# Will this change to a Trainium2 kernel pass its check?

The kernel runs 3 model parts in a row (gemma, jetmoe, whisper) on the 8 cores of one Trainium2 chip. It is written with Tile and Bass and kept as a source tree under src/, which a build step joins into one file. The check builds it, runs it in the instruction-level simulator with the race detector on, and compares the outputs with a reference. The source before the change passes.

## The change

~~~diff
--- a/src/jetmoe/body.py
+++ b/src/jetmoe/body.py
@@ -83,28 +83,27 @@
     down_pieces(k, p, numbers)
     return first
 def rows_section(k, p):
-    groups, end = [g for i in AHEAD for g in BATCHES[i]], COMPLETE[0] + 1
+    groups, (first, second) = (0, 1), COMPLETE[:2]
     with section(k.tc, "rows") as done:
         p.down.spent = p.spent
-        count = take_pieces(k, p, done, range(START, end))
+        count = take_pieces(k, p, done, range(START, first + 2))
+        turn_windows(k, p, 0)
+        count = take_pieces(k, p, done, range(first + 2, second + 1), count)
         k.nc.tensor.wait_ge(p.upped, N_BANKS)
         shared_down_products(k, p, 0)
-        shared_down_products(k, p, 1)
-        for g in groups:
-            turn_windows(k, p, g)
-        shared_down_products(k, p, 2)
-        shared_down_products(k, p, 3)
-        k.nc.tensor.wait_ge(p.rows[groups[0]], 2)
-        take_pieces(k, p, done, range(end, end + 1), count)
+        turn_windows(k, p, 1)
+        for b in range(1, TB):
+            shared_down_products(k, p, b)
+        k.nc.tensor.wait_ge(p.rows[0], 2)
+        take_pieces(k, p, done, range(second + 1, second + 2), count)
         p.settle(lambda: add_nothing(k))
         for which in (DVE, ACT):
             for g in groups:
                 cut_windows(k, p, g, which)
-            if which == ACT:
-                take_shared_rows(k, p, (0, 1))
-            for g in groups:
+                if (g, which) == (1, ACT):
+                    take_shared_rows(k, p, (0,))
                 copy_rows(k, p, g, which)
-        take_shared_rows(k, p, (2, 3))
+        take_shared_rows(k, p, range(1, TB))
         for i in AHEAD:
             done(p.rows[BATCHES[i][-1]], 2, k.y_send[i])
         shared = [shared_down_bank(k, b) for b in range(2)]
@@ -155,7 +154,7 @@
     shared_rows_exchange(k)
     k.ex_hidden.to_root(k.beside, everyone=True)
     between()
-    pieces_section(k, p, range(COMPLETE[0] + 2, SUMS_AT))
+    pieces_section(k, p, range(COMPLETE[1] + 2, SUMS_AT))
     for i in AHEAD:
         for g in BATCHES[i]:
             start_sums(k, g)
--- a/src/jetmoe/config.py
+++ b/src/jetmoe/config.py
@@ -27,9 +27,9 @@
 BATCHES = ((0,), (1,), (2, 3))
 AHEAD, LAST = (0, 1), 2
 IN_SBUF = (2, 4, 6)
-DOWN = [(r, 2, 0, 10) for r in range(0, 22, 2)] + [(r, min(5, 22 - r), 10, 6) for r in range(0, 22, 5)]
-COMPLETE = (10, 10, 15, 15)
-SUMS_AT = 13
+DOWN = [(r, min(rows, NF - r), col, cols) for col, cols, rows in ((0, 6, 5), (6, 4, 8), (10, 6, 5)) for r in range(0, NF, rows)]
+COMPLETE = (4, 7, 12, 12)
+SUMS_AT = 10
 SEND_BEHIND = 2 * N_PIECES + COMPLETE[0] + 1
 FSJ = FSL // 16
 HALVES = ((0, 6), (6, FSJ))
~~~

## Review

The diff reshapes DOWN, COMPLETE and SUMS_AT in config.py and reorders the section called rows in body.py. Which waits, counts and helper calls surround rows_section, and which functions use COMPLETE and SUMS_AT there?

~~~text
$ cat -n src/jetmoe/body.py | sed -n '40,119p'
40	    if step == TB - 1:
41	        k.hidden = shared_gather_send(k, 0)
42	def last_tile(k):
43	    order = """
44	        squares:3 transpose:3 gather:3 half:3:0:dve norms:3:4 half:3:1:dve turn:2 products:3 gathered prepare_scales
45	    """
46	    play(k, order, STAGES)
47	    k.hidden += shared_gather_send(k, 1)
48	def connect_hidden(k):
49	    k.hidden_tiles()
50	    landings = [tile for _, _, landing in k.beside for tile in landing]
51	    sends = len(HALVES) * len(HIDDEN) + len(k.beside)
52	    k.ex_hidden = open_exchange(k, [k.hs_all, *landings], sends, 1, "b", patient=False)
53	def connect(k, following):
54	    k.received_tiles(following)
55	    remote = [k.s_recv, *k.y_recv, k.following]
56	    k.ex = open_exchange(k, remote, SENDS, 1, "a", patient=False)
57	def shared_expert(k):
58	    play(k, "load_slots", STAGES)
59	def gate_up_section(k, p):
60	    nc = k.nc
61	    with section(k.tc, "gate_up") as done:
62	        k.shape_reg = nc.tensor.shape_register(0)
63	        nc.tensor.move_shape([k.shape_reg], [[(1, k.n_slots)]])
64	        shared_activate(k, TB - 1, p)
65	        gate_projection(k, p)
66	        activate_gate(k, p)
67	        up_projection(k, p)
68	        multiply_up(k, p)
69	        used = [k.hsT[-1], k.hs_last, k.sg_last, k.rstd, k.c.ident, k.rs_wide, k.pick, k.slot_rstd]
70	        done(p.tile3, 4, *used, k.hid, *k.bank, *k.ring.read())
71	        done(p.upped, N_BANKS, k.sg, k.hT)
72	def down_start_section(k, p):
73	    with section(k.tc, "down_start") as done:
74	        p.down = Reader(k.ring, k.nc.tensor, p, 2 * N_PIECES, len(DOWN), P)
75	        down_pieces(k, p, range(START), p.begun)
76	        summing = [k.bank[b] for b, (first, _) in enumerate(DOWN_BANKS) if first < DOWN[0][3]]
77	        done(p.begun, 1, k.hid, *summing, *k.ring.read())
78	def take_pieces(k, p, done, numbers, first=1):
79	    for n in numbers:
80	        if not k.ring.has_later(2 * N_PIECES + n):
81	            done(p.spent, first, k.ring.slots[(2 * N_PIECES + n) % k.ring.n])
82	            first += 1
83	    down_pieces(k, p, numbers)
84	    return first
85	def rows_section(k, p):
86	    groups, end = [g for i in AHEAD for g in BATCHES[i]], COMPLETE[0] + 1
87	    with section(k.tc, "rows") as done:
88	        p.down.spent = p.spent
89	        count = take_pieces(k, p, done, range(START, end))
90	        k.nc.tensor.wait_ge(p.upped, N_BANKS)
91	        shared_down_products(k, p, 0)
92	        shared_down_products(k, p, 1)
93	        for g in groups:
94	            turn_windows(k, p, g)
95	        shared_down_products(k, p, 2)
96	        shared_down_products(k, p, 3)
97	        k.nc.tensor.wait_ge(p.rows[groups[0]], 2)
98	        take_pieces(k, p, done, range(end, end + 1), count)
99	        p.settle(lambda: add_nothing(k))
100	        for which in (DVE, ACT):
101	            for g in groups:
102	                cut_windows(k, p, g, which)
103	            if which == ACT:
104	                take_shared_rows(k, p, (0, 1))
105	            for g in groups:
106	                copy_rows(k, p, g, which)
107	        take_shared_rows(k, p, (2, 3))
108	        for i in AHEAD:
109	            done(p.rows[BATCHES[i][-1]], 2, k.y_send[i])
110	        shared = [shared_down_bank(k, b) for b in range(2)]
111	        done(p.sent, TB, k.s_send, k.hs_all, k.wsd, *shared)
112	        done(p.rows[groups[-1]], 2, k.yw, k.c.ident, k.c.zeros, k.hid, *k.bank[:-2])
113	        k.nc.gpsimd.wait_ge(k.ring.freed, SEND_BEHIND)
114	def pieces_section(k, p, numbers):
115	    with section(k.tc, f"pieces{numbers[0]}") as done:
116	        count = take_pieces(k, p, done, numbers)
117	        p.settle(lambda: add_nothing(k))
118	        done(p.spent, count - 1, k.hid, k.c.zeros, *(k.bank[b] for b in LAST_BANKS))
119	def last_section(k, p):
~~~

The lines show a wait on p.upped before the shared products, a wait on p.rows of the first group before the last piece, done calls with p.begun, p.spent, p.sent and p.rows, and line 76 choosing banks by DOWN[0][3]; besides line 86, no user of COMPLETE or SUMS_AT stands there. Where across src are these names, the DOWN lists, START and the helpers set and read?

~~~text
$ grep -rnE '\bDOWN\b|COMPLETE|SUMS_AT|\bSTART\b|DOWN_BANKS|LAST_BANKS|SEND_BEHIND|def (down_pieces|turn_windows|cut_windows|copy_rows|take_shared_rows|shared_down_products|shared_down_bank|add_nothing|settle|section|has_later)\b' src
src/jetmoe/down.py:5:from src.jetmoe.config import CAP, COMPLETE, DOWN, GROUPS, NF, N_GROUPS, PER_BANK, STRIDE, WIN, in_batch
src/jetmoe/down.py:6:from src.jetmoe.plan import CUT_BANKS, DOWN_BANKS, LAST_BANKS, TURN_BANKS
src/jetmoe/down.py:9:    return Sums(k.bank, DOWN_BANKS, CAP, STRIDE)
src/jetmoe/down.py:11:    _, rows, col, cols = DOWN[n]
src/jetmoe/down.py:12:    groups = [GROUPS[g] for g in range(N_GROUPS) if COMPLETE[g] == n]
src/jetmoe/down.py:15:def down_pieces(k, p, pieces, *begun):
src/jetmoe/down.py:18:        row, _, col, cols = DOWN[n]
src/jetmoe/down.py:20:        ends = {sum(GROUPS[g]) - 1: p.full[g] for g in range(N_GROUPS) if COMPLETE[g] == n}
src/jetmoe/down.py:24:            if n <= COMPLETE[0] and need > seen:
src/jetmoe/down.py:31:def add_nothing(k):
src/jetmoe/down.py:32:    place = k.bank[LAST_BANKS[0]][:, PER_BANK * STRIDE : PER_BANK * STRIDE + 1]
src/jetmoe/down.py:34:def cut_windows(k, p, g, which):
src/jetmoe/down.py:38:    at, n = DOWN_BANKS[b]
src/jetmoe/down.py:44:def turn_windows(k, p, g):
src/jetmoe/down.py:55:def copy_rows(k, p, g, which):
src/jetmoe/body.py:8:    AHEAD, BATCHES, COMPLETE, DOWN, E, HALVES, HIDDEN, LAST, N_GROUPS, N_PIECES, SEND_BEHIND, SENDS, START, SUMS_AT, TB,
src/jetmoe/body.py:16:from src.jetmoe.plan import CUT_BANKS, DOWN_BANKS, LAST_BANKS, LATE, TURN_BANKS
src/jetmoe/body.py:74:        p.down = Reader(k.ring, k.nc.tensor, p, 2 * N_PIECES, len(DOWN), P)
src/jetmoe/body.py:75:        down_pieces(k, p, range(START), p.begun)
src/jetmoe/body.py:76:        summing = [k.bank[b] for b, (first, _) in enumerate(DOWN_BANKS) if first < DOWN[0][3]]
src/jetmoe/body.py:86:    groups, end = [g for i in AHEAD for g in BATCHES[i]], COMPLETE[0] + 1
src/jetmoe/body.py:89:        count = take_pieces(k, p, done, range(START, end))
src/jetmoe/body.py:113:        k.nc.gpsimd.wait_ge(k.ring.freed, SEND_BEHIND)
src/jetmoe/body.py:118:        done(p.spent, count - 1, k.hid, k.c.zeros, *(k.bank[b] for b in LAST_BANKS))
src/jetmoe/body.py:121:        take_pieces(k, p, done, range(SUMS_AT, len(DOWN)))
src/jetmoe/body.py:158:    pieces_section(k, p, range(COMPLETE[0] + 2, SUMS_AT))
src/jetmoe/config.py:23:START = 3
src/jetmoe/config.py:30:DOWN = [(r, 2, 0, 10) for r in range(0, 22, 2)] + [(r, min(5, 22 - r), 10, 6) for r in range(0, 22, 5)]
src/jetmoe/config.py:31:COMPLETE = (10, 10, 15, 15)
src/jetmoe/config.py:32:SUMS_AT = 13
src/jetmoe/config.py:33:SEND_BEHIND = 2 * N_PIECES + COMPLETE[0] + 1
src/jetmoe/shared.py:52:def shared_down_bank(k, b):
src/jetmoe/shared.py:56:def shared_down_products(k, p, b):
src/jetmoe/shared.py:65:def take_shared_rows(k, p, tiles):
src/jetmoe/plan.py:46:DOWN_BANKS = ((0, 3), (3, 3), (6, 2), (8, 2), (10, 3), (13, 3))
src/jetmoe/plan.py:50:LAST_BANKS = (4, 5)
src/jetmoe/loads.py:6:from src.jetmoe.config import DOWN, DSL, E, FSJ, FSL, ND, N_PIECES, OWN, PIECE, ROWS, TB
src/jetmoe/loads.py:29:    return pieces + [Piece(v[:, r : r + nr, c * P : (c + nc) * P], (nr, nc * P)) for r, nr, c, nc in DOWN]
src/common/sync.py:16:def section(tc, name, after=None):
src/common/sync.py:53:    def settle(self, issue):
(44 lines in all)
~~~

The grep shows down.py using COMPLETE and DOWN in its helpers, DOWN_BANKS at plan.py line 46, START as 3 and loads.py line 29 building pieces from DOWN. Line 24 of down.py tests COMPLETE[0] on a wait. What do down_pieces, cut_windows, turn_windows and copy_rows wait on, write and increment?

~~~text
$ cat -n src/jetmoe/down.py | sed -n '1,75p'
1	import concourse.bass as bass
2	from src.common.hw import ACT, BF16, DVE, N_CORES, P, engine, ts
3	from src.common.products import take
4	from src.common.ring import Sums
5	from src.jetmoe.config import CAP, COMPLETE, DOWN, GROUPS, NF, N_GROUPS, PER_BANK, STRIDE, WIN, in_batch
6	from src.jetmoe.plan import CUT_BANKS, DOWN_BANKS, LAST_BANKS, TURN_BANKS
7	from src.jetmoe.routed import slots_matmul
8	def down_sums(k):
9	    return Sums(k.bank, DOWN_BANKS, CAP, STRIDE)
10	def down_order(n):
11	    _, rows, col, cols = DOWN[n]
12	    groups = [GROUPS[g] for g in range(N_GROUPS) if COMPLETE[g] == n]
13	    spans = [range(first - col, first - col + count) for first, count in groups] or [range(cols)]
14	    return [(a, c) for span in spans for a in range(rows) for c in span]
15	def down_pieces(k, p, pieces, *begun):
16	    seen, sums = 0, down_sums(k)
17	    for n in pieces:
18	        row, _, col, cols = DOWN[n]
19	        piece = p.down.piece(n)
20	        ends = {sum(GROUPS[g]) - 1: p.full[g] for g in range(N_GROUPS) if COMPLETE[g] == n}
21	        for a, c in down_order(n):
22	            fb, blk = row + a, col + c
23	            need = max(sums.find(blk)[0], fb // PER_BANK) + 1
24	            if n <= COMPLETE[0] and need > seen:
25	                k.nc.tensor.wait_ge(p.upped, need)
26	                seen = need
27	            w, start, last = piece[:, ts(a * cols + c, P)], fb == 0 and sums.opens(blk), fb == NF - 1
28	            mm = slots_matmul(k, sums[blk], w, k.hid[:, fb, :], fb == 0, start=start, stop=last)
29	            p.down.took(n, mm, *begun, *([ends[blk]] if last and blk in ends else ()))
30	            begun = ()
31	def add_nothing(k):
32	    place = k.bank[LAST_BANKS[0]][:, PER_BANK * STRIDE : PER_BANK * STRIDE + 1]
33	    return k.nc.tensor.matmul(place, k.c.zeros[:, 0:P], k.c.zero_columns(1), start=False, stop=False, skip_group_check=True)
34	def cut_windows(k, p, g, which):
35	    if which not in CUT_BANKS[g]:
36	        return
37	    b, sums = CUT_BANKS[g][which], down_sums(k)
38	    at, n = DOWN_BANKS[b]
39	    engine(k.nc, which).wait_ge(p.full[g], 1)
40	    for c in range(N_CORES):
41	        src = sums.all_of(b)[:, :, bass.ds(k.start_of[c], WIN)].rearrange("p a (u r) -> p a u r", u=2)
42	        last = take(k.nc, which, k.yw[:, at : at + n, :, c, :], src)
43	    last.then_inc(p.cut[g], 1)
44	def turn_windows(k, p, g):
45	    nc = k.nc
46	    first, n = GROUPS[g]
47	    nc.tensor.wait_ge(p.cut[g], len(CUT_BANKS[g]))
48	    if g and TURN_BANKS[g] == TURN_BANKS[g - 1]:
49	        nc.tensor.wait_ge(p.rows[g - 1], 2)
50	    for u, b in enumerate(TURN_BANKS[g]):
51	        tb = k.bank[b][:].bitcast(BF16)
52	        for a in range(n):
53	            mm = nc.tensor.transpose(tb[:, ts(a, P)], k.yw[:, first + a, u].rearrange("p s r -> p (s r)"), k.c.ident[:])
54	            p(mm, *[p.turned[g]] * (a == n - 1))
55	def copy_rows(k, p, g, which):
56	    _, n = GROUPS[g]
57	    u = (DVE, ACT).index(which)
58	    engine(k.nc, which).wait_ge(p.turned[g], u + 1)
59	    i, at = in_batch(g)
60	    src, dst = k.bank[TURN_BANKS[g][u]][:].bitcast(BF16)[:, 0 : n * P], k.y_send[i][:, u, at : at + n * P]
61	    take(k.nc, which, dst, src).then_inc(p.rows[g], 1)
~~~

The earlier grep placed DOWN_BANKS at plan.py line 46 and LAST_BANKS at line 50, and body.py imports CUT_BANKS and TURN_BANKS from the same file. Which PSUM banks hold the sums, the turned windows and the cut windows, and what other memory does plan.py place beside them?

~~~text
$ cat -n src/jetmoe/plan.py | sed -n '1,70p'
1	from src.common.arena import SLOT, area
2	from src.common.hw import ACT, DVE
3	REGIONS = dict(
4	    gates=area("A", 4416, 160),
5	    small=area("H1", 0, 2 * SLOT),
6	    ws=area("D2", SLOT, 5632),
7	    ws_first=area("H2", 18688, 5632),
8	    hT=area("D0 D1", 20992, 5376),
9	    last=area("C", 2 * SLOT, 1088),
10	    more=area("C", 17536, 448),
11	    xT=area("D0 D1", 26368, 8192),
12	    hsT=area("F", 13824, 4608),
13	    hsT_last=area("D0 D1", 34560, 1536),
14	    s_send=area("D2", 2 * SLOT, 2048),
15	    hs_all=area("F", 0, 11264),
16	    next=area("F", 11264, 2560),
17	    s_recv=area("H2", 0, 4096),
18	    y_recv=area("A B", 0, 5120),
19	    y_recv_last=area("A B", 5120, 3072),
20	    near=area("E", 0, 8704),
21	    own=area("H2", 19520, 2560),
22	    own_last=area("H2", 22720, 1536),
23	    sg=area("H2", 4736, 14784),
24	    hid=area("D0 D1", 26368, 7392),
25	    yw=area("D2", SLOT, SLOT),
26	    y_send=area("D0 D1", 20992, 5120),
27	    y_send_last=area("F G", 24576, 3072),
28	    slot0=area("H1", 2 * SLOT, SLOT),
29	    slot1=area("C", 0, SLOT),
30	    slot2=area("C", SLOT, SLOT),
31	    slot3=area("D0", 0, SLOT),
32	    slot4=area("D3", 0, SLOT),
33	    slot5=area("D3", SLOT, SLOT),
34	    slot6=area("H0", 0, SLOT),
35	    slot7=area("H0", SLOT, SLOT),
36	    slot8=area("H0", 2 * SLOT, SLOT),
37	    slot9=area("D2", 0, SLOT),
38	    slot10=area("D2", SLOT, SLOT),
39	    slot11=area("E", 0, SLOT),
40	    slot12=area("D0", SLOT, SLOT),
41	    slot13=area("G", 0, SLOT),
42	    dense=area("C"),
43	    dense_w=area("H1", 2 * SLOT, SLOT),
44	)
45	BANKS = dict(route=6, weigh=7)
46	DOWN_BANKS = ((0, 3), (3, 3), (6, 2), (8, 2), (10, 3), (13, 3))
47	CUT_BANKS = ({DVE: 0, ACT: 1}, {DVE: 2, ACT: 3}, {DVE: 4}, {ACT: 5})
48	TURN_BANKS = ((4, 5), (0, 1), (2, 3), (4, 5))
49	SUM_BANKS = ({DVE: 2, ACT: 3}, {DVE: 6, ACT: 7}, {ACT: 0}, {ACT: 1})
50	LAST_BANKS = (4, 5)
51	LATE_BANKS = (0, 1)
52	LATE, KEPT = ("own", "small", "y_recv_last", "y_send_last"), ("near", "next", "own_last")
~~~

turn_windows waits on p.cut, copy_rows on p.turned; TURN_BANKS puts group 0 in banks 4 and 5, group 1 in 0 and 1; yw shares slot10's place. Open hazards: bank reuse before p.upped, yw over a live slot10, shared bank order, spent counts, and piece size. The grep placed the shared products at shared.py line 56. Which banks and waits do they use?

~~~text
$ cat -n src/jetmoe/shared.py | sed -n '18,84p'
18	        act.then_inc(p.tile3, 1)
19	        nc.vector.wait_ge(p.tile3, 1)
20	    for h, half in enumerate(HALVES):
21	        up, gate = by_block(bank[:, FSL : 2 * FSL], *half), by_block(sg[:], *half)
22	        mult = nc.vector.scalar_tensor_tensor(hs[:, 0 : half[1] - half[0], h, :], up, rs, gate, ALU.mult, ALU.mult)
23	    if p is not None:
24	        mult.then_inc(p.tile3, 1)
25	def turned_place(k, b):
26	    return k.bank[(7, 7, 0, 7)[b]][:].bitcast(BF16)[:, 0 : TURNS * P].rearrange("p (j q) -> p j q", j=TURNS)
27	def shared_turn(k, b, p=None):
28	    nc, tb, hs = k.nc, turned_place(k, b), k.hs[b] if p is None else k.hs_last
29	    if p is not None:
30	        nc.tensor.wait_ge(p.tile3, 2)
31	    both = HALVES[1][1] - HALVES[1][0]
32	    blocks = [hs[:, j].rearrange("p h i -> p (h i)") for j in range(both)] + [hs[:, j, 0, :] for j in range(both, TURNS)]
33	    turn = transpose_all(nc, k.c.ident[:], [(tb[0 : src.shape[1], j, :], src) for j, src in enumerate(blocks)])
34	    if p is not None:
35	        turn.then_inc(p.tile3, 1)
36	        nc.scalar.wait_ge(p.tile3, 3)
37	    n = next(n for n, (_, end) in enumerate(HIDDEN) if b < end)
38	    mine = k.hsT[n][:, b - HIDDEN[n][0]]
39	    take(nc, ACT, mine[0:32, 0:both], tb[0:32, 0:both])
40	    copy = take(nc, ACT, mine[0:16, both:], tb[0:16, both:])
41	    if p is not None:
42	        copy.then_inc(p.tile3, 1)
43	def shared_gather_send(k, n):
44	    tiles, mine = slice(*HIDDEN[n]), k.hsT[n]
45	    return [
46	        k.ex_hidden.everyone(
47	            k.hs_all[:, tiles, first:end, :], mine[16 * h : 16 * (h + 1), :, 0 : end - first, :],
48	            "R i b j q -> S (R i) b j q", later=True,
49	        )
50	        for h, (first, end) in enumerate(HALVES)
51	    ]
52	def shared_down_bank(k, b):
53	    return k.bank[N_BANKS - 2 + b % 2]
54	def shared_down_place(k, b):
55	    return shared_down_bank(k, b)[:, ts(b // 2, DSL)]
56	def shared_down_products(k, p, b):
57	    if b >= 2:
58	        k.nc.tensor.wait_ge(p.sent, b - 1)
59	    for j in range(FSJ):
60	        mm = k.nc.tensor.matmul(
61	            shared_down_place(k, b), k.hs_all[:, b, j, :], k.wsd[:, j, :],
62	            start=j == 0, stop=j == FSJ - 1, skip_group_check=True,
63	        )
64	        p(mm, *[p.summed] * (j == FSJ - 1))
65	def take_shared_rows(k, p, tiles):
66	    for b in tiles:
67	        k.nc.scalar.wait_ge(p.summed, b + 1)
68	        take(k.nc, ACT, k.s_send[:, b, :], shared_down_place(k, b)).then_inc(p.sent, 1)
69	def shared_rows_exchange(k):
70	    rows = k.s_recv[:].rearrange("m (r f) -> m r f", r=N_CORES)
71	    k.ex.everyone(rows, k.s_send[:], rearrange="R (S i) b f -> S (i b) R f")
~~~

The diff edits DOWN, COMPLETE and SUMS_AT in config.py, whose line 23 sets START to 3 and whose unchanged line 33 derives SEND_BEHIND from COMPLETE[0]. The pieces of 8 rows by 4 columns are new. What are GROUPS, PER_BANK, N_PIECES, CAP, NF and the ring slots?

~~~text
$ cat -n src/jetmoe/config.py | sed -n '1,60p'
1	from src.common.hw import EIGHT, N_CORES, P
2	T = 512
3	TB = T // P
4	D = 2048
5	ND = D // P
6	E = 8
7	F = 2816
8	NF = F // P
9	FS = 1408
10	FSL = FS // N_CORES
11	OWN = T // N_CORES
12	ROWS = OWN // TB
13	EPS = 1e-5
14	CAP = 168
15	WIN = 32
16	STRIDE = 170
17	PER_BANK = 3
18	UNIT = 2048
19	PIECE = 2 * UNIT
20	N_PIECES = ND * F // PIECE
21	BLOCKS_PER_PIECE = PIECE // P
22	RING = 14
23	START = 3
24	BANKWISE = 3
25	GROUPS = ((0, 6), (6, 4), (10, 3), (13, 3))
26	N_GROUPS = len(GROUPS)
27	BATCHES = ((0,), (1,), (2, 3))
28	AHEAD, LAST = (0, 1), 2
29	IN_SBUF = (2, 4, 6)
30	DOWN = [(r, 2, 0, 10) for r in range(0, 22, 2)] + [(r, min(5, 22 - r), 10, 6) for r in range(0, 22, 5)]
31	COMPLETE = (10, 10, 15, 15)
32	SUMS_AT = 13
33	SEND_BEHIND = 2 * N_PIECES + COMPLETE[0] + 1
34	FSJ = FSL // 16
35	HALVES = ((0, 6), (6, FSJ))
36	TURNS = HALVES[0][1]
37	HIDDEN = ((0, 2), (2, 3), (3, TB))
38	DSL = D // N_CORES
39	SENDS = 1 + len(BATCHES) + 2
40	def batch_columns(i):
41	    first, (last, n) = GROUPS[BATCHES[i][0]][0], GROUPS[BATCHES[i][-1]]
42	    return slice(first * P, (last + n) * P)
43	def batch_width(i):
44	    return batch_columns(i).stop - batch_columns(i).start
45	def in_batch(g):
46	    i = next(i for i, groups in enumerate(BATCHES) if g in groups)
47	    return i, GROUPS[g][0] * P - batch_columns(i).start
48	def input_shard_spec() -> dict[str, tuple]:
49	    return {
50	        "w_gate": (EIGHT, None, None),
51	        "w_up": (EIGHT, None, None),
52	        "w_down": (EIGHT, None, None),
53	        "w_sg": (None, EIGHT),
54	        "w_su": (None, EIGHT),
55	        "w_sd": (None, EIGHT),
56	    }
~~~

The body.py lines hold Reader calls with 2 * N_PIECES and k.ring.has_later, and down.py imports Sums from src/common/ring.py. The new DOWN shifts which piece fills which slot. How do the ring and Reader free slots and count freed and spent?

~~~text
$ cat -n src/common/ring.py | sed -n '1,80p'
1	from math import prod
2	from typing import NamedTuple
3	from src.common.hw import ts
4	from src.common.sync import section
5	class Piece(NamedTuple):
6	    src: object
7	    shape: tuple
8	class Ring:
9	    def __init__(self, program, n, pieces):
10	        self.tc, self.nc, sems = program.tc, program.nc, program.sems
11	        self.fed, self.freed, self.issued = sems.ring("fed", n), sems.get("freed"), sems.get("issued")
12	        self.n, self.pieces, self.slots = n, list(pieces), {}
13	        self.parts = [1] * len(self.pieces)
14	        self.used = {}
15	    def feed(self, name, numbers, after=None, parts=1):
16	        sync = self.nc.sync
17	        with section(self.tc, name, after) as done:
18	            done(self.issued, 1, *(self.slots[slot] for slot in sorted({i % self.n for i in numbers})))
19	            sync.sem_inc(self.issued, 1)
20	            for i in numbers:
21	                if i >= self.n:
22	                    sync.wait_ge(self.freed, i - self.n + 1)
23	                src, shape = self.pieces[i]
24	                dst, self.parts[i], width = self._place(i, shape), parts, shape[-1] // parts
25	                for n in range(parts):
26	                    at = (slice(None),) * len(shape) + (ts(n, width),)
27	                    sync.dma_start(out=dst[at], in_=src[at]).then_inc(self.fed[i % self.n], 16)
28	    def _place(self, i, shape):
29	        dst = self.slots[i % self.n][:, 0 : prod(shape)]
30	        return dst.rearrange("p (a d) -> p a d", a=shape[0]) if len(shape) == 2 else dst
31	    def wait(self, engine, i):
32	        engine.wait_ge(self.fed[i % self.n], 16 * sum(self.parts[i % self.n : i + 1 : self.n]))
33	    def piece(self, i):
34	        self.used[i % self.n] = self.slots[i % self.n]
35	        return self.slots[i % self.n]
36	    def read(self):
37	        used, self.used = list(self.used.values()), {}
38	        return used
39	    def has_later(self, i):
40	        return i + self.n < len(self.pieces)
41	    def last_pieces(self):
42	        return [i for i in range(len(self.pieces)) if not self.has_later(i)]
43	class Sums:
44	    def __init__(self, banks, spans, width, stride):
45	        self.banks, self.spans, self.width, self.stride = banks, spans, width, stride
46	    def find(self, n):
47	        return next((b, n - first) for b, (first, count) in enumerate(self.spans) if first <= n < first + count)
48	    def opens(self, n):
49	        return self.find(n)[1] == 0
50	    def completes(self, n):
51	        b, place = self.find(n)
52	        return place == self.spans[b][1] - 1
53	    def __getitem__(self, n):
54	        b, place = self.find(n)
55	        return self.banks[b][:, place * self.stride : place * self.stride + self.width]
56	    def all_of(self, b):
57	        columns = self.banks[b][:, 0 : self.spans[b][1] * self.stride]
58	        return columns.rearrange("p (a s) -> p a s", s=self.stride)[:, :, 0 : self.width]
59	def spans(count, per_bank):
60	    return [(first, min(per_bank, count - first)) for first in range(0, count, per_bank)]
61	class Reader:
62	    def __init__(self, ring, engine, signal, first, pieces, block, spent=None):
63	        self.ring, self.engine, self.signal, self.first, self.spent = ring, engine, signal, first, spent
64	        self.left = [prod(ring.pieces[first + n].shape) // block for n in range(pieces)]
65	        self.waited = 0
66	    def piece(self, n):
67	        while self.waited <= n:
68	            self.ring.wait(self.engine, self.first + self.waited)
69	            self.waited += 1
70	        return self.ring.piece(self.first + n)
71	    def took(self, n, instruction, *sems):
72	        self.left[n] -= 1
73	        if self.left[n] == 0:
74	            sems = [*sems, self.ring.freed]
75	            if self.spent is not None and not self.ring.has_later(self.first + n):
76	                sems.append(self.spent)
77	        self.signal(instruction, *sems)
~~~

The ring lines show the place of a piece as its number modulo the ring, and took passes one instruction with a list of semaphores to self.signal; PIECE is 4096 elements, which 8 by 4 by 128 fills exactly. shared.py keeps banks N_BANKS - 2 and N_BANKS - 1. The grep placed section and settle in src/common/sync.py. How are several semaphores on one instruction spread?

~~~text
$ cat -n src/common/sync.py | sed -n '1,80p'
1	from contextlib import contextmanager
2	from concourse import mybir
3	from src.common.hw import SP, engine
4	class Semaphores:
5	    def __init__(self, tc):
6	        self.tc, self.held = tc, {}
7	    def get(self, name):
8	        if name not in self.held:
9	            self.held[name] = self.tc.alloc_semaphore(name)
10	        return self.held[name]
11	    def ring(self, name, n):
12	        return [self.get(f"{name}{i}") for i in range(n)]
13	    def engines(self, *names):
14	        return [self.get(f"by_{name}") for name in names]
15	@contextmanager
16	def section(tc, name, after=None):
17	    listed = {}
18	    def done(sem, value, *tiles):
19	        listed.setdefault((sem, value), []).extend(tile[:] for tile in tiles)
20	    with tc.tile_critical(name=name, done=listed) as inner:
21	        if after is not None:
22	            start_after(tc, inner, after)
23	        yield done
24	def start_after(tc, instruction, earlier, reason="(no reason given)"):
25	    info = mybir.DependencyInfo(mybir.DependencyClass.Sync, mybir.DependencyReason.DATA)
26	    tc.add_manual_dep(instruction, earlier.ins.name, info, reason=reason)
27	def no_wait(tc, later, earlier, reason):
28	    tc.declare_no_dep(later.ins, earlier.ins, reason=reason)
29	def shift_code(nc, nops):
30	    for which, (n, tile) in nops.items():
31	        waiter = engine(nc, which)
32	        for _ in range(n):
33	            waiter.keepalive_nop([waiter.lower_ap(tile[:])])
34	def look_back(nc, *spent, on=SP):
35	    waiter = engine(nc, on)
36	    waiter.keepalive_nop([waiter.lower_ap(tile[:]) for tile in spent])
37	def in_turn(completed, jobs, first=0):
38	    for n, (on, issue, sem) in enumerate(jobs):
39	        on.wait_ge(completed, first + n + 1)
40	        issue().then_inc(sem, 1)
41	class Signals:
42	    def __init__(self, sems, *names, **rings):
43	        self.owed = []
44	        for name in names:
45	            setattr(self, name, sems.get(name))
46	        for name, n in rings.items():
47	            setattr(self, name, sems.ring(name, n))
48	    def __call__(self, instruction, *sems):
49	        queue = [*self.owed, *sems]
50	        if queue:
51	            instruction.then_inc(queue[0], 1)
52	        self.owed = queue[1:]
53	    def settle(self, issue):
54	        while self.owed:
55	            self(issue())
~~~

take_pieces restarts its count at 1 in pieces_section, now range(9, 10). The diff's hunk near line 158 of body.py sets that range. In what order do the sections, sends and feeds follow, and where does p come from?

~~~text
$ cat -n src/jetmoe/body.py | sed -n '114,185p'
114	def pieces_section(k, p, numbers):
115	    with section(k.tc, f"pieces{numbers[0]}") as done:
116	        count = take_pieces(k, p, done, numbers)
117	        p.settle(lambda: add_nothing(k))
118	        done(p.spent, count - 1, k.hid, k.c.zeros, *(k.bank[b] for b in LAST_BANKS))
119	def last_section(k, p):
120	    with section(k.tc, "last") as done:
121	        take_pieces(k, p, done, range(SUMS_AT, len(DOWN)))
122	        for g in BATCHES[LAST]:
123	            turn_windows(k, p, g)
124	        for which in (DVE, ACT):
125	            for g in BATCHES[LAST]:
126	                cut_windows(k, p, g, which)
127	            for g in BATCHES[LAST]:
128	                copy_rows(k, p, g, which)
129	        used = {b for g in BATCHES[LAST] for b in (*CUT_BANKS[g].values(), *TURN_BANKS[g])}
130	        done(p.rows[N_GROUPS - 1], 2, k.yw, k.c.ident, k.hid, k.y_send[LAST], *(k.bank[b] for b in sorted(used)))
131	def routed_expert(k):
132	    p = k.p
133	    gate_up_section(k, p)
134	    k.ring.feed("ring_end", range(k.ring.n, len(k.ring.pieces)))
135	    with k.tc.manual_schedule():
136	        k.hidden += shared_gather_send(k, 2)
137	        load_window_starts(k)
138	        written = {DVE: k.hid, ACT: k.hsT[-1], POOL: k.rstd}
139	        shift_code(k.nc, {which: (n, written[which]) for which, n in LEAP.items()})
140	    for arrival in k.hidden:
141	        k.ex_hidden.arrive(arrival)
142	    down_start_section(k, p)
143	    k.row_tiles()
144	def overflow_check(k):
145	    flag = k.nc.values_load(k.flag[:], min_val=0, max_val=N_CORES * E + E)
146	    with k.tc.If(flag > 0):
147	        recompute_dense(k)
148	def down_and_sums(k, between):
149	    p = k.p
150	    k.ex_hidden.settle()
151	    rows_section(k, p)
152	    k.free("hs_all")
153	    k.own_tiles()
154	    k.rows = {i: send_rows(k, i) for i in AHEAD}
155	    shared_rows_exchange(k)
156	    k.ex_hidden.to_root(k.beside, everyone=True)
157	    between()
158	    pieces_section(k, p, range(COMPLETE[0] + 2, SUMS_AT))
159	    for i in AHEAD:
160	        for g in BATCHES[i]:
161	            start_sums(k, g)
162	    for i in AHEAD:
163	        finish_batch(k, i)
164	        hand_on(k, i)
165	    k.handed = k.copied
166	    k.last_rows_tile()
167	    last_section(k, p)
168	    k.free(*(f"slot{i}" for i in range(k.ring.n)))
169	    k.finished_tiles()
170	    k.ex_root = open_exchange(k, k.finished, len(BATCHES), 0, "c")
171	    for g in BATCHES[LAST]:
172	        start_sums(k, g)
173	    k.rows[LAST] = send_rows(k, LAST)
174	    k.ex_root.meet(*k.finished)
175	    k.ex.settle()
176	    overflow_check(k)
177	def finish_batch(k, i):
178	    k.ex.arrive(k.rows[i])
179	    for g in BATCHES[i]:
180	        finish_sums(k, g)
181	def finish_last(k):
182	    finish_batch(k, LAST)
183	    k.map.let_go()
184	    k.free(*LATE)
~~~

sync.py shows Signals putting one semaphore on each instruction and owing the rest; body.py lines 61 to 184 show p as k.p, ring_end fed before down_start, and the slots freed at line 168. Open: slots 7, 8 and 9 lose their later pieces, and spent counts restart. Which slots are freed where, and where are signals and upped defined?

~~~text
$ grep -rnE 'def (row_tiles|own_tiles|finished_tiles|last_rows_tile|received_tiles|hidden_tiles|free|tile|place)\b|\.free\(|Signals\(|N_BANKS\b|upped|SLOT\b =|SLOT =|ring\.feed|Ring\(|last_pieces|"slot|in REGIONS|has_later|p\.spent|ring\.freed' src
src/jetmoe/dispatch.py:44:    k.slot_rstd = k.small("slot_rstd", [P, CAP], F32)
src/jetmoe/down.py:6:from src.jetmoe.plan import CUT_BANKS, DOWN_BANKS, LAST_BANKS, TURN_BANKS
src/jetmoe/down.py:9:    return Sums(k.bank, DOWN_BANKS, CAP, STRIDE)
src/jetmoe/down.py:25:                k.nc.tensor.wait_ge(p.upped, need)
src/jetmoe/down.py:38:    at, n = DOWN_BANKS[b]
src/jetmoe/down.py:48:    if g and TURN_BANKS[g] == TURN_BANKS[g - 1]:
src/jetmoe/down.py:50:    for u, b in enumerate(TURN_BANKS[g]):
src/jetmoe/down.py:60:    src, dst = k.bank[TURN_BANKS[g][u]][:].bitcast(BF16)[:, 0 : n * P], k.y_send[i][:, u, at : at + n * P]
src/jetmoe/body.py:2:from src.common.hw import ACT, AF, DVE, N_BANKS, N_CORES, P, POOL
src/jetmoe/body.py:16:from src.jetmoe.plan import CUT_BANKS, DOWN_BANKS, LAST_BANKS, LATE, TURN_BANKS
src/jetmoe/body.py:71:        done(p.upped, N_BANKS, k.sg, k.hT)
src/jetmoe/body.py:76:        summing = [k.bank[b] for b, (first, _) in enumerate(DOWN_BANKS) if first < DOWN[0][3]]
src/jetmoe/body.py:80:        if not k.ring.has_later(2 * N_PIECES + n):
src/jetmoe/body.py:81:            done(p.spent, first, k.ring.slots[(2 * N_PIECES + n) % k.ring.n])
src/jetmoe/body.py:88:        p.down.spent = p.spent
src/jetmoe/body.py:90:        k.nc.tensor.wait_ge(p.upped, N_BANKS)
src/jetmoe/body.py:113:        k.nc.gpsimd.wait_ge(k.ring.freed, SEND_BEHIND)
src/jetmoe/body.py:118:        done(p.spent, count - 1, k.hid, k.c.zeros, *(k.bank[b] for b in LAST_BANKS))
src/jetmoe/body.py:129:        used = {b for g in BATCHES[LAST] for b in (*CUT_BANKS[g].values(), *TURN_BANKS[g])}
src/jetmoe/body.py:134:    k.ring.feed("ring_end", range(k.ring.n, len(k.ring.pieces)))
src/jetmoe/body.py:152:    k.free("hs_all")
src/jetmoe/body.py:168:    k.free(*(f"slot{i}" for i in range(k.ring.n)))
src/jetmoe/body.py:184:    k.free(*LATE)
src/jetmoe/layer.py:1:from src.common.hw import BF16, F32, N_BANKS, N_CORES, P
src/jetmoe/layer.py:18:        self.ring = Ring(program, RING, weight_pieces(self.ins))
src/jetmoe/layer.py:22:        self.ring.slots |= {i: self.tile(f"slot{i}", f"ring{i}", [P, PIECE]) for i in numbers}
src/jetmoe/layer.py:26:        self.bank = self.map.hold(range(N_BANKS), [P, 512])
src/jetmoe/layer.py:30:    def hidden_tiles(self):
src/jetmoe/layer.py:34:    def received_tiles(self, following):
src/jetmoe/layer.py:35:        self.free("gates")
src/jetmoe/layer.py:43:    def own_tiles(self):
src/jetmoe/layer.py:47:    def finished_tiles(self):
src/jetmoe/layer.py:55:        self.free("xT")
src/jetmoe/layer.py:58:    def row_tiles(self):
src/jetmoe/layer.py:59:        self.free("slot10", "hsT", "hT")
src/jetmoe/layer.py:62:    def last_rows_tile(self):
src/jetmoe/layer.py:63:        self.free("slot13")
src/jetmoe/layer.py:69:        names = ("tile3", "scales", "gated", "silu", "scaled", "upped", "filled", "begun", "summed", "sent", "spent")
src/jetmoe/overflow.py:48:    k.free("dense", "dense_w")
src/jetmoe/overflow.py:53:    def tile(name, shape, dtype=BF16, region="dense"):
(82 lines in all)
~~~

The grep lists slot10 freed in row_tiles, slot13 in last_rows_tile and the rest at body.py line 168, and layer.py line 69 names the signals; it did not show the writer of p.upped. The open points are which tiles follow slots 7, 8, 9 and 13. What do own_tiles, row_tiles, last_rows_tile and finished_tiles place and release?

~~~text
$ cat -n src/jetmoe/layer.py | sed -n '14,80p'
14	        self.ws = {}
15	        self.resume = None
16	        self.beside = []
17	        self.p = Pipeline(self)
18	        self.ring = Ring(program, RING, weight_pieces(self.ins))
19	    def small(self, name, shape, dtype=BF16):
20	        return self.tile("small", name, shape, dtype)
21	    def slots(self, *numbers):
22	        self.ring.slots |= {i: self.tile(f"slot{i}", f"ring{i}", [P, PIECE]) for i in numbers}
23	    def input_tiles(self):
24	        self.hT = self.tile("hT", "hT", [P, ND, CAP])
25	        self.xT = [self.tile("xT", f"xT{i}", [P, ND, P]) for i in range(2)]
26	        self.bank = self.map.hold(range(N_BANKS), [P, 512])
27	        self.ssq, self.rstd = self.small("ssq", [P, TB], F32), self.small("rstd", [P, TB], F32)
28	        self.sg_s = self.small("sg_s", [P, FSL], F32)
29	        self.hs = [self.tile(region, f"hs{b}", [P, TURNS, 2, 16]) for b, region in enumerate(("small", "small", "more"))]
30	    def hidden_tiles(self):
31	        regions = ("hsT", "hsT", "hsT_last")
32	        self.hsT = [self.tile(regions[n], f"hsT{n}", [P, end - first, TURNS, P]) for n, (first, end) in enumerate(HIDDEN)]
33	        self.hs_all = self.tile("hs_all", "hs_all", [P, TB, FSJ, P])
34	    def received_tiles(self, following):
35	        self.free("gates")
36	        self.following = self.tile("next", "next_x", following)
37	        tile = self.tile
38	        self.s_recv = tile("s_recv", "s_recv", [OWN, D])
39	        self.y_recv = [self.batch_tile("y_recv", i) for i in range(len(BATCHES))]
40	        self.hs_last = tile("last", "hs_last", [P, TURNS, 2, 16])
41	        self.sg_last = tile("last", "sg_last", [P, FSL], F32)
42	        self.s_send = tile("s_send", "s_send", [P, TB, DSL])
43	    def own_tiles(self):
44	        self.own = [
45	            self.tile("own_last" if i == LAST else "own", f"own{i}", [OWN, batch_width(i)]) for i in range(len(BATCHES))
46	        ]
47	    def finished_tiles(self):
48	        self.near, self.far = [], []
49	        for i, in_sbuf in enumerate(IN_SBUF):
50	            n, rows = batch_width(i), T - in_sbuf * OWN
51	            self.near.append(self.tile("near", f"near{i}", [P, in_sbuf // 2, n]))
52	            self.far.append(self.nc.dram_tensor(f"far{i}", [rows, n], BF16) if rows else None)
53	        self.finished = [*self.near, *(far[:, :] for far in self.far if far is not None)]
54	    def routed_tiles(self):
55	        self.free("xT")
56	        self.sg = self.tile("sg", "sg", [P, NF, CAP], F32)
57	        self.hid = self.tile("hid", "hid", [P, NF, CAP])
58	    def row_tiles(self):
59	        self.free("slot10", "hsT", "hT")
60	        self.yw = self.tile("yw", "yw", [P, ND, 2, N_CORES, 16])
61	        self.y_send = [self.batch_tile("y_send", i) for i in AHEAD]
62	    def last_rows_tile(self):
63	        self.free("slot13")
64	        self.y_send.append(self.batch_tile("y_send", LAST))
65	    def batch_tile(self, name, i):
66	        return self.tile(name + "_last" * (i == LAST), f"{name}{i}", [P, 2, batch_width(i)])
67	class Pipeline(Signals):
68	    def __init__(self, k):
69	        names = ("tile3", "scales", "gated", "silu", "scaled", "upped", "filled", "begun", "summed", "sent", "spent")
70	        super().__init__(k.sems, *names, **dict.fromkeys(("full", "cut", "turned", "rows"), N_GROUPS))
~~~

layer.py shows near, own, yw, y_send and the last y_send tile, and plan.py puts none of these over slots 7, 8 or 9. What stays open is the early turn of group 0 in banks 4 and 5 before the wait on N_BANKS. down.py imports slots_matmul from routed.py. Which lines there increment p.upped, in what order and after which bank reads?

~~~text
$ grep -rnE 'def |upped|filled|wait_ge|k\.bank|k\.hid|for |up_sums|multiply|scalar_tensor|tensor_tensor|tensor_mul' src/jetmoe/routed.py
10:def slots_matmul(k, out, lhsT, rhs, first, **how):
12:        out, rhs = (ap.shape_from_register(k.shape_reg) for ap in (out, rhs))
15:    def __init__(self, k, p, phase):
18:    def run(self, order, before=()):
20:        for j, f in order:
26:            self.reader.took(i, mm, *[p.filled] * (last and sums.completes(f)))
28:def hidden_sums(k):
29:    return Sums(k.bank, spans(NF, PER_BANK), CAP, STRIDE)
30:def gate_projection(k, p):
31:    last, wait = NF - 1, k.nc.tensor.wait_ge
33:    def rows(first, end, blocks):
34:        return [(j, f) for j in range(first, end) for f in blocks]
40:    slot_scales(k, p, k.bank[N_BANKS - 1][:, STRIDE : STRIDE + CAP])
44:def up_projection(k, p):
45:    wait = k.nc.tensor.wait_ge
46:    freed = {(0, PER_BANK * b): lambda b=b: wait(p.gated, b + 1) for b in range(N_BANKS)}
47:    order = [(j, f) for first, n in hidden_sums(k).spans for j in range(BANKWISE) for f in range(first, first + n)]
48:    Projection(k, p, 1).run(order + [(j, f) for j in range(BANKWISE, ND) for f in range(NF)], freed)
49:def activate_gate(k, p):
51:    def scale(dst, src):
54:    def silu(values):
56:    gates = [k.sg[:, first : first + n, :] for first, n in sums.spans]
57:    in_turn(p.filled, [(nc.vector, scale(gate, sums.all_of(b)), p.gated) for b, gate in enumerate(gates)])
58:    in_turn(p.gated, [(nc.scalar, silu(gate), p.silu) for gate in gates])
59:    in_turn(p.silu, [(nc.vector, scale(gate, gate), p.scaled) for gate in gates])
60:def multiply_up(k, p):
62:    k.nc.vector.wait_ge(p.scaled, N_BANKS)
63:    def multiply(b, first, n):
65:        return lambda: combine(k.nc, k.hid[:, blocks, :], sums.all_of(b), k.sg[:, blocks, :], ALU.mult)
66:    in_turn(p.filled, [(k.nc.vector, multiply(b, *span), p.upped) for b, span in enumerate(sums.spans)], N_BANKS)
~~~

The routed.py lines show VectorE incrementing p.upped once per bank in span order, each product reading that bank and writing k.hid. So need 8 at block 21 (21 // 3 + 1) drains all eight banks before piece 4 ends. The library code that checks done lists was not opened. Does the changed kernel pass the check?

## Verdict

1. Change: DOWN becomes 13 pieces, completing groups 0 and 1 at pieces 4 and 7; group 0 is turned before the N_BANKS wait and shared products.
2. Banks 4 and 5: formerly body.py:90 preceded the turn. Now piece 4 ends at block 21, so down.py:23-25 waits 21 // 3 + 1 = 8 on p.upped, which routed.py:66 raises bank by bank. Piece 8 still waits for rows[0] to reach 2.
3. Banks 0 and 1: turn 1 follows turn 0 on TensorE, which waited for both cuts (down.py:47).
4. yw over slot10: piece 2 precedes full[0] on TensorE, and cuts wait for it (down.py:39).
5. Blocking: sync.py:48-52 owes extra signals, but full[0] goes first on piece 4's last product and full[1] on piece 7's. ScalarE takes tile 0 between cut 1 and copy 1; product 0 precedes turn 1. Products 2 and 3 wait for sent 1 and 2, supplied by shared.py:65-68.
6. Ring: 8 * 4 * 128 = 4096 fits PIECE. Slots 7, 8 and 9 lose later pieces; src/jetmoe/plan.py puts no other jetmoe tile there. Spent counts 1 to 6 match pieces 3 to 8. SEND_BEHIND, 22 + 5 = 27, is reachable.
7. Weightiest: the early turn in banks 4 and 5, closed by step 2. The library's check of done lists was not read and stays open, likely harmless because the later sections already restart counts at 1.

Forecast: passes.

## The check

~~~text
tile_stack_gemma_jetmoe_whisper_b.py: 50 modules, 3309 lines
Relative error of output 0 in the simulator: 8.000e-03
Relative error of output 1 in the simulator: 9.048e-03
Relative error of output 2 in the simulator: 1.020e-02
1 passed
~~~

## What the pass rests on

The check passed with relative errors near 0.01, as forecast; it does not show why. The diff puts turn_windows of group 1 before products 1 to 3, and shared.py lines 57 to 58 and 65 to 68 with down.py line 58 make this order matter. Does the kernel stop when the turn moves behind those products?

In rows_section TensorE turns group 1 before shared products 1 to 3. This order keeps two waits from facing each other: product 3 waits for p.sent to reach 2, the second increment comes from ScalarE's take of tile 1, and ScalarE issues that take after its copy of group 1, which waits for p.turned[1] to reach 2. With the turn behind product 3, TensorE should wait on p.sent at 1 while ScalarE waits on p.turned[1] at 0: a deadlock of the run with both semaphores named.

~~~diff
--- a/src/jetmoe/body.py
+++ b/src/jetmoe/body.py
@@ -91,9 +91,9 @@
         count = take_pieces(k, p, done, range(first + 2, second + 1), count)
         k.nc.tensor.wait_ge(p.upped, N_BANKS)
         shared_down_products(k, p, 0)
-        turn_windows(k, p, 1)
         for b in range(1, TB):
             shared_down_products(k, p, b)
+        turn_windows(k, p, 1)
         k.nc.tensor.wait_ge(p.rows[0], 2)
         take_pieces(k, p, done, range(second + 1, second + 2), count)
         p.settle(lambda: add_nothing(k))
~~~

Likely a deadlock of the run: TensorE should wait for sent at 2 with the value 1, ScalarE and VectorE for the turned semaphore of group 1. Likely no race is reported first.

~~~text
tile_stack_gemma_jetmoe_whisper_b.py: 50 modules, 3309 lines
E   concourse.bass_interp.DeadlockException: Deadlock detected!
Core 4 deadlocked waiting for Sem185 (turned1), sem=0 is_ge 1 in I-6412
Core 4 deadlocked waiting for Sem189 (rows1), sem=0 is_ge 2 in I-6457
Core 4 deadlocked waiting for Sem174 (sent), sem=1 is_ge 4 in I-30480
Core 4 deadlocked waiting for Sem185 (turned1), sem=0 is_ge 2 in I-6436
Core 4 deadlocked waiting for Sem174 (sent), sem=1 is_ge 2 in I-6338
(cores stuck: [0, 1, 2, 3, 4, 5, 6, 7]; every core's waits and its program are in check.log)
1 failed
~~~

## Why

In src/jetmoe/body.py the changed rows_section turns group 1 on TensorE before shared products 1 to 3. Product 3 waits for p.sent to reach 2 (shared.py:57-58). ScalarE makes that second increment in its take of tile 1, queued behind its copy of group 1, which waits for p.turned[1] to reach 2 (down.py:58). With the turn moved behind product 3, the run deadlocked, with sent at 1 and turned1 at 0. The runs do not isolate the early turn of group 0 in banks 4 and 5: down.py:24-25 makes TensorE wait for p.upped to reach 8 within piece 4, and no run removed that wait. In both passing orders, the ScalarE takes that TensorE awaited through p.sent depended on TensorE work queued ahead of that wait; in the failing order, one depended on work behind it.

Read before the verdict: src/jetmoe/body.py:40-119, src/jetmoe/down.py:1-75, src/jetmoe/plan.py:1-70, src/jetmoe/shared.py:18-84, src/jetmoe/config.py:1-60, src/common/ring.py:1-80, src/common/sync.py:1-80, src/jetmoe/body.py:114-185, src/jetmoe/layer.py:14-80.
